# Will this change to a Trainium2 kernel pass its check?

The kernel runs 3 model parts in a row (ditxl, bertb, codegen350) on the 8 cores of one Trainium2 chip. It is written with Tile and Bass and kept as a source tree under src/, which a build step joins into one file. The check builds it, runs it in the instruction-level simulator with the race detector on, and compares the outputs with a reference. The source before the change passes.

## The change

~~~diff
--- a/src/codegen350/mix.py
+++ b/src/codegen350/mix.py
@@ -18,9 +18,9 @@
             same = mask[:].rearrange("p (b h) -> p b h", h=MY_HEADS).unsqueeze(1).broadcast_to([128, BLOCKS, BLOCK_SEQS, MY_HEADS])
             env.nc.vector.tensor_tensor(pm[:, m, :, parity, :, :], w, same, op=MUL)
     turn_blocks(env, "acc", [p4[:, i, :, :, :].rearrange("b r h s -> b (r h s)") for i in range(2 * PAIRS)], 128, put, rows=SEQS)
-def run(env):
+def run(env, role):
     nc, pm = env.nc, env.buf("c_pm")
-    ps = env.bank("acc")[:, 0 : BLOCKS * 16].rearrange("p (n c) -> p n c", c=16)
+    ps = env.bank(role)[:, 0 : BLOCKS * 16].rearrange("p (n c) -> p n c", c=16)
     for m in range(PAIRS):
         for n in range(BLOCKS):
             values = env.buf(f"c_values{n // (BLOCKS // 2)}")[:, n % (BLOCKS // 2), m * 128 : (m + 1) * 128]
--- a/src/common/ffn.py
+++ b/src/common/ffn.py
@@ -30,7 +30,9 @@
         env.pipeline.run(bank, ps, pairs, engine, lambda: copy(view[:, :, m, :], ps.rearrange("p (s t) -> p s t", s=8)), part)
 def total(env, role, parts, n):
     ps = env.bank(role)[:, 0:n]
-    for r in range(8):
+    add(env, ps, parts, range(8))
+    return ps
+def add(env, ps, parts, cores):
+    for r in cores:
         env.nc.tensor.matmul(ps, lhsT=env.buf("ident")[:], rhs=parts[:, r, :], start=r == 0, stop=r == 7)
-    return ps
 
--- a/src/ditxl/ffn.py
+++ b/src/ditxl/ffn.py
@@ -10,8 +10,18 @@
     ffn.down(env, env.buf("d_w_down"), env.buf(f"d_hid{n}"), FFN_K, KT, env.buf(f"d_part{n}")[:], role, rhythm, ms)
 def send(env, n):
     env.exchange.scatter(env.buf(f"in_y{n}")[:], env.buf(f"d_part{n}")[:], "R p S f -> S p R f")
+def by_feature(ps):
+    return ps.rearrange("p (k t) -> p k t", t=OWN)
 def total(env, n, role="row"):
-    return ffn.total(env, role, env.buf(f"in_y{n}"), KT * OWN).rearrange("p (k t) -> p k t", t=OWN)
+    return by_feature(ffn.total(env, role, env.buf(f"in_y{n}"), KT * OWN))
+class Total:
+    def __init__(self, env, n, role):
+        self.env, self.parts, self.ps = env, env.buf(f"in_y{n}"), env.bank(role)[:, 0 : KT * OWN]
+    def first(self):
+        ffn.add(self.env, self.ps, self.parts, range(0, 4))
+    def second(self):
+        ffn.add(self.env, self.ps, self.parts, range(4, 8))
+        return by_feature(self.ps)
 def finish(env, n, ps):
     nc, t = env.nc, env.buf(f"d_t{n}")
     nc.vector.tensor_tensor(t[:], ps, wide(env.buf("d_mod")[:, 5 * KT : 6 * KT]), op=MUL)
--- a/src/ditxl/plan.py
+++ b/src/ditxl/plan.py
@@ -37,7 +37,7 @@
         out += [Buf(f"d_q{h}", (128, TOKENS), BF16, "start", "ffA"), Buf(f"d_k{h}", (128, TOKENS), BF16, "start", "ffA")]
     spans = {
         "A": (("attA", "attA"), ("attA", "oA"), ("oA", "oA"), ("oA", "oA"), ("ffA", "ffA"), ("ffA", "bo")),
-        "B": (("oA", "ffA"), ("ffA", "bx"), ("bx", "bx"), ("bx", "bx"), ("bo", "cx"), ("cout", "cout")),
+        "B": (("oA", "ffA"), ("ffA", "bx"), ("bx", "bx"), ("bx", "bx"), ("bo", "cx"), ("cmix", "cmix")),
     }
     for n, (att, mix, o, norm, ff, y) in spans.items():
         wide = (128, KT, OWN)
@@ -59,7 +59,7 @@
             Buf(f"d_part{n}", (128, 8, KT * OWN), BF16, ff[0], y[0]),
             Buf(f"d_t{n}", wide, F32, y[0], y[0]),
             Buf(f"d_y{n}", wide, BF16, *y),
-            Buf(f"d_rows{n}", (OWN, WIDTH), BF16, *{"A": ("batt", "cx"), "B": ("cout", "cout")}[n]),
+            Buf(f"d_rows{n}", (OWN, WIDTH), BF16, *{"A": ("batt", "cx"), "B": ("cmix", "cout")}[n]),
         ]
     return out
 VECTOR_ROWS = 2 + 2 + 9 + 4 + 1 + 9
--- a/src/schedule.py
+++ b/src/schedule.py
@@ -188,23 +188,26 @@
     c_qkv.spread_queries(env)
     c_qkv.new_score(env)
     c_ffn.up(env, (2,))
+    half_b = ffn.Total(env, "B", "acc")
+    half_b.first()
     env.enter("cscore")
     scores.matmuls(env)
     c_ffn.up(env, (3,))
     env.tables.use(LN_EXP)
     scores.softmax(env)
     down.ffn()
+    sums = half_b.second()
     env.enter("cmix")
     mix.new_value(env)
     mix.turn(env, mix.spread(env))
+    ffn.finish(env, "B", sums)
     c_out.new_share(env, down.halves)
-    mix.run(env)
-    env.enter("cout")
-    c_out.share(env, down.halves)
-    ffn.finish(env, "B", ffn.total(env, "B", "fill"))
+    mix.run(env, "fill")
     out.turn(env, "B", "acc", [env.nc.vector.tensor_copy, env.nc.scalar.copy])
     out.send(env, "B")
     out.store(env, "B", 0)
+    env.enter("cout")
+    c_out.share(env, down.halves)
     c_out.finish(env)
     c_out.store(env)
 
~~~

## Review

The change moves the sum of block B into two halves on bank role "acc", moves ffn.finish and the row turn of B before cout, and gives mix.run the role "fill". The diff shows that between ffn.Total.first and second stand scores.matmuls, c_ffn.up(3), scores.softmax and down.ffn. Hazard one is another tile taking the "acc" bank while the half sum stays open. Which lines in src/ ask for a bank, and with which role?

~~~text
$ grep -rnE 'bank\(|"acc"|roles?\b.*=|banks' src
src/ditxl/mod.py:5:    ps = env.bank("row")[:, 0:KT]
src/ditxl/mod.py:18:        out = env.bank(role)[0:1, 0:step]
src/ditxl/mod.py:26:    view = env.bank(role)[:, 0 : this.chunks * 8].rearrange("p (c r) -> p c r", r=8)
src/ditxl/ffn.py:5:def up(env, n, role="acc", ms=None, later=None):
src/ditxl/ffn.py:9:def down(env, n, role="acc", rhythm="AD", ms=None):
src/ditxl/ffn.py:13:def total(env, n, role="row"):
src/ditxl/ffn.py:14:    return ffn.total(env, role, env.buf(f"in_y{n}"), KT * OWN).rearrange("p (k t) -> p k t", t=OWN)
src/ditxl/qkv.py:12:def features(env, name, half, heads=range(MY_HEADS), rhythm="AD", role="acc"):
src/ditxl/qkv.py:20:def values(env, tiles, rhythm="A", role="fill"):
src/ditxl/qkv.py:23:        ps = env.bank(role)[:, 0:MY_WIDTH]
src/ditxl/ln1.py:34:        turn_blocks(env, "acc", blocks, 128, lambda ps: out.affine(dst, ps, gain[:, KT + k : KT + k + 1], mod[:, k : k + 1]))
src/ditxl/oproj.py:12:    turn_blocks(env, role, [rows[:, k * 128 : (k + 1) * 128] for k in range(KT)], 128, lambda ps: env.nc.vector.tensor_copy(mixT[:], ps), rows=OWN)
src/ditxl/oproj.py:13:def project(env, n, role, between=lambda: None):
src/ditxl/oproj.py:18:        att = env.bank(role)[:, 0 : len(ms) * OWN].rearrange("p (k t) -> p k t", t=OWN)
src/ditxl/oproj.py:27:def norm(env, n, role="row", meanwhile=()):
src/schedule.py:15:ROLES = {"acc": [(b, 1) for b in range(4)], "big": [(0, 2), (2, 2)], "pv": [(4, 1)], "row": [(5, 1)], "fill": [(6, 1), (7, 1)], "duo": [(6, 2), (4, 2)], "six": [(b, 1) for b in (0, 1, 2, 3, 6, 7)]}
src/schedule.py:21:    with tc.sbuf_pool(name="arena", bufs=1) as sbuf, tc.psum_pool(name="banks", bufs=1) as psum:
src/schedule.py:102:    qkv.features(env, "q", 0, [0], "D", "acc")
src/schedule.py:205:    out.turn(env, "B", "acc", [env.nc.vector.tensor_copy, env.nc.scalar.copy])
src/common/warm.py:7:def warm(env, n, role="fill"):
src/common/warm.py:8:    ps = env.bank(role)[:, 0:512]
src/common/outputs.py:2:def rows_of(env, role, y, n_k, tokens, rows, copies, step=5):
src/common/arena.py:53:        self.roles, self.turn = roles, {r: 0 for r in roles}
src/common/arena.py:66:    def bank(self, role, dtype=F32):
src/common/arena.py:67:        banks = self.roles[role]
src/common/arena.py:68:        first, n = banks[self.turn[role] % len(banks)]
src/common/arena.py:69:        self.turn[role] += 1
src/common/arena.py:71:        return self.psum_pool.tile([P, cols], dtype, name=f"{role}{first}", offset=first * BANK_BYTES)
src/common/transposes.py:2:def turn_blocks(env, role, ins, width, copy, rows=P):
src/common/transposes.py:4:    ps = env.bank(role, BF16)
src/common/vectors.py:21:        ps = env.bank(role, BF16)[:, 0 : n + n % 2]
src/common/env.py:8:    def bank(self, role, dtype=None):
src/common/env.py:9:        return self.arena.bank(role) if dtype is None else self.arena.bank(role, dtype)
src/common/linear.py:10:        ps = env.bank(role)[0:length, 0:n]
src/common/attention.py:5:def row_max(env, q, k, negmax, n_keys, tiles=range(Q_TILES), role="big"):
src/common/attention.py:8:        ps = env.bank(role)[:, 0 : chunks * 512].rearrange("p (c n) -> p c n", n=512)
src/common/attention.py:12:def put_max(env, q, negmax, role="row"):
src/common/attention.py:14:    ps = env.bank(role)
src/common/attention.py:21:def weights(env, q, k, p, scale, key_tiles, role="big", pairs=None):
src/common/attention.py:25:        ps = env.bank(role).rearrange("p (c n) -> p c n", n=512)
(67 lines in all)
~~~

The printed part shows the rotation in arena.py lines 66-71 and ROLES at schedule.py line 15: "acc" walks banks 0 to 3, "fill" banks 6 and 7, "big" overlaps 0 to 3. The codegen350 lines were cut off. Which bank requests are in src/codegen350?

~~~text
$ grep -rnE 'bank\(|"(acc|big|pv|row|fill|duo|six)"|role' src/codegen350
src/codegen350/mix.py:20:    turn_blocks(env, "acc", [p4[:, i, :, :, :].rearrange("b r h s -> b (r h s)") for i in range(2 * PAIRS)], 128, put, rows=SEQS)
src/codegen350/mix.py:23:    ps = env.bank("acc")[:, 0 : BLOCKS * 16].rearrange("p (n c) -> p n c", c=16)
src/codegen350/mix.py:40:    turn_blocks(env, "acc", [vp[:].rearrange("b h e -> b (h e)")], 128, copy, rows=SEQS)
src/codegen350/norm.py:29:        turn_blocks(env, "acc", [by_k[:, k, :], by_k[:, k + 1, :]], 128, put)
src/codegen350/ffn.py:10:        project(env, "fill", env.buf("c_w_up"), lambda k, rows: h[:, k, SKIP:], [tiles(MY_HIDDEN)[m]], ks, SEQS, lambda i, ps: evac(m, ps))
src/codegen350/ffn.py:13:        self.env, self.halves = env, [env.bank(role)[0:SEQS, 0:512] for role in ("pv", "row")]
src/codegen350/cache.py:11:        ps, keys = env.bank("fill", BF16)[:, 0:512], env.buf(f"c_keys{n // HALF_BLOCKS}")
src/codegen350/scores.py:8:    ps = env.bank("acc")[:, 0 : SEQS * 4].rearrange("p (b g) -> p b g", g=4)
src/codegen350/scores.py:18:    ps = env.bank("acc")[0:SEQS, 0:256].rearrange("p (i c) -> p i c", i=2)
src/codegen350/qkv.py:7:    ps = env.bank("acc")[0:SEQS, 0 : 3 * MY_WIDTH]
src/codegen350/qkv.py:26:    ps = env.bank("acc")[:, 0 : MY_HEADS * SEQS].rearrange("p (h b) -> p h b", b=SEQS)
src/codegen350/out.py:19:        ps = env.bank("acc")[0:OWN, 0:512]
~~~

The rotation of arena.py lines 66-71 places PSUM tiles at fixed offsets, one tile per request. What do the lines of src/common/arena.py do for SBUF placement, phases and enter?

~~~text
$ cat -n src/common/arena.py | sed -n '1,80p'
1	from dataclasses import dataclass
2	from src.common.types import BF16, F32, P
3	ALIGN = 64
4	BANK_BYTES = 2048
5	@dataclass(frozen=True)
6	class Buf:
7	    name: str
8	    shape: tuple
9	    dtype: object
10	    first: str
11	    last: str
12	    @property
13	    def bytes(self):
14	        n = 4 if self.dtype == F32 else 2
15	        for d in self.shape[1:]:
16	            n *= d
17	        return -(-n // ALIGN) * ALIGN
18	def lay_out(bufs, order):
19	    span = {b.name: (order[b.first], order[b.last]) for b in bufs}
20	    assert len(span) == len(bufs), "two buffers of one name"
21	    length = lambda b: span[b.name][1] - span[b.name][0]
22	    keys = [
23	        lambda b: (-b.bytes, b.name),
24	        lambda b: (-length(b), -b.bytes, b.name),
25	        lambda b: (-b.bytes * (1 + length(b)), b.name),
26	        lambda b: (b.bytes < 4096, -length(b), -b.bytes, b.name),
27	        lambda b: (b.bytes < 4096, span[b.name][0], -b.bytes, b.name),
28	    ]
29	    return min((first_fit(sorted(bufs, key=k), span) for k in keys), key=lambda at: max(at[b.name] + b.bytes for b in bufs))
30	def first_fit(bufs, span):
31	    done, at = [], {}
32	    for b in bufs:
33	        lo, hi = span[b.name]
34	        assert lo <= hi, b.name
35	        busy = sorted((at[c.name], at[c.name] + c.bytes) for c in done if span[c.name][0] <= hi and lo <= span[c.name][1])
36	        pos = 0
37	        for start, end in busy:
38	            if pos + b.bytes <= start:
39	                break
40	            pos = max(pos, end)
41	        at[b.name] = pos
42	        done.append(b)
43	    return at
44	class Arena:
45	    def __init__(self, tc, sbuf_pool, psum_pool, stages, bufs, roles, limit):
46	        self.tc, self.sbuf_pool, self.psum_pool = tc, sbuf_pool, psum_pool
47	        self.order = {s: i for i, s in enumerate(stages)}
48	        self.bufs = {b.name: b for b in bufs}
49	        self.at = lay_out(bufs, self.order)
50	        self.top = max(self.at[b.name] + b.bytes for b in bufs)
51	        assert self.top <= limit, f"the SBUF plan needs {self.top} of {limit} bytes"
52	        self.tiles, self.by_tensor, self.stage = {}, {}, stages[0]
53	        self.roles, self.turn = roles, {r: 0 for r in roles}
54	    def enter(self, stage):
55	        self.stage = stage
56	    def __getitem__(self, name):
57	        b = self.bufs[name]
58	        now = self.order[self.stage]
59	        assert self.order[b.first] <= now <= self.order[b.last], f"{name} used in {self.stage}, planned {b.first}..{b.last}"
60	        if name not in self.tiles:
61	            tile = self.tiles[name] = self.sbuf_pool.tile(list(b.shape), b.dtype, name=name, offset=self.at[name])
62	            self.by_tensor[tile.tensor.name] = tile
63	        return self.tiles[name]
64	    def whole(self, ap):
65	        return self.by_tensor[ap.tensor.name]
66	    def bank(self, role, dtype=F32):
67	        banks = self.roles[role]
68	        first, n = banks[self.turn[role] % len(banks)]
69	        self.turn[role] += 1
70	        cols = n * BANK_BYTES // (2 if dtype == BF16 else 4)
71	        return self.psum_pool.tile([P, cols], dtype, name=f"{role}{first}", offset=first * BANK_BYTES)
~~~

src/common/arena.py lines 66-71 advance "acc" by one bank for each request, and lines 57-59 assert a buffer's span each time it is looked up by name. The first hazard: a fourth "acc" request between half_b and ffn.finish lands on its bank. How many requests do new_value, turn and spread in mix.py make?

~~~text
$ cat -n src/codegen350/mix.py | sed -n '1,45p'
1	from src.codegen350.config import BLOCKS, BLOCK_SEQS, HEAD, MY_HEADS, PAIRS, SEQS
2	from src.codegen350.scores import P_NEW, RECIP, W_NEW
3	from src.common.ordering import side_by_side
4	from src.common.transposes import turn_blocks
5	from src.common.types import MUL
6	def spread(env):
7	    nc, new, p, p4 = env.nc, env.buf("c_new"), env.buf("c_p"), env.buf("c_p4")
8	    for h in range(MY_HEADS):
9	        copies = p[:, :, h, :].unsqueeze(2).broadcast_to([SEQS, 2 * PAIRS, 4, 16])
10	        nc.vector.tensor_scalar_mul(p4[:, :, :, h, :], copies, new[:, RECIP, h : h + 1])
11	    return p4
12	def turn(env, p4):
13	    pm, mask = env.buf("c_pm"), env.buf("mask")
14	    def put(ps):
15	        for i in [parity * PAIRS + m for m in range(PAIRS) for parity in range(2)]:
16	            parity, m = divmod(i, PAIRS)
17	            w = ps[:, i, :].rearrange("p (n b) -> p n b", b=BLOCK_SEQS).unsqueeze(3).broadcast_to([128, BLOCKS, BLOCK_SEQS, MY_HEADS])
18	            same = mask[:].rearrange("p (b h) -> p b h", h=MY_HEADS).unsqueeze(1).broadcast_to([128, BLOCKS, BLOCK_SEQS, MY_HEADS])
19	            env.nc.vector.tensor_tensor(pm[:, m, :, parity, :, :], w, same, op=MUL)
20	    turn_blocks(env, "acc", [p4[:, i, :, :, :].rearrange("b r h s -> b (r h s)") for i in range(2 * PAIRS)], 128, put, rows=SEQS)
21	def run(env):
22	    nc, pm = env.nc, env.buf("c_pm")
23	    ps = env.bank("acc")[:, 0 : BLOCKS * 16].rearrange("p (n c) -> p n c", c=16)
24	    for m in range(PAIRS):
25	        for n in range(BLOCKS):
26	            values = env.buf(f"c_values{n // (BLOCKS // 2)}")[:, n % (BLOCKS // 2), m * 128 : (m + 1) * 128]
27	            rhs = pm[:, m, n, :, :, :].rearrange("p i b h -> p (i b h)")
28	            nc.tensor.matmul(ps[:, n, :], lhsT=values, rhs=rhs, start=m + n == 0, stop=m == PAIRS - 1, skip_group_check=True)
29	    mixT, halves = env.buf("c_mixT"), []
30	    for parity, copy in ((0, nc.vector.tensor_copy), (1, nc.scalar.copy)):
31	        rows = slice(parity * HEAD, (parity + 1) * HEAD)
32	        src = ps[rows, :, parity * 8 : (parity + 1) * 8].rearrange("p n (b h) -> p h n b", h=MY_HEADS)
33	        halves.append(copy(mixT[rows, :, :].rearrange("p h (n b) -> p h n b", b=BLOCK_SEQS), src))
34	    side_by_side(env, *halves)
35	def new_value(env):
36	    nc, new, vp = env.nc, env.buf("c_new"), env.buf("c_vp")
37	    nc.vector.tensor_tensor(new[:, W_NEW, :], new[:, P_NEW, :], new[:, RECIP, :], op=MUL)
38	    nc.vector.tensor_tensor(vp[:], env.buf("c_val")[:], new[:, W_NEW, :].unsqueeze(2).broadcast_to([SEQS, MY_HEADS, HEAD]), op=MUL)
39	    copy = lambda ps: nc.scalar.copy(env.buf("c_vpT")[:], ps[:, 0, :])
40	    turn_blocks(env, "acc", [vp[:].rearrange("b h e -> b (h e)")], 128, copy, rows=SEQS)
~~~

mix.py asks "acc" once in the line 20 turn and once in the line 40 turn. The scores.py requests at lines 8 and 18 are known from the earlier search. The helper turn_blocks also asks for a bank. How many banks does one call of turn_blocks in src/common/transposes.py take?

~~~text
$ cat -n src/common/transposes.py | sed -n '1,30p'
1	from src.common.types import BF16, P
2	def turn_blocks(env, role, ins, width, copy, rows=P):
3	    nc, ident = env.nc, env.buf("ident")
4	    ps = env.bank(role, BF16)
5	    view = ps[0:width, 0 : len(ins) * rows].rearrange("p (n r) -> p n r", r=rows)
6	    for i, block in enumerate(ins):
7	        env.last_matmul = nc.tensor.transpose(view[:, i, :], block, ident[0:rows, 0:rows])
8	    copy(view)
~~~

turn_blocks takes one bank per call, so matmuls, softmax, new_value and turn ask "acc" four times between half_b and ffn.finish, and the fourth lands on the bank of half_b; src/codegen350/ffn.py names "fill", "pv" and "row" in its lines 10 and 13. The fate of an older tile whose bank is taken anew depends on the library, and the pages under docs/ may state the rule. Which lines of docs/ speak of explicit offsets, overlapping tiles, release or a deadlock?

~~~text
$ grep -rnE 'offset=|overlap|[Rr]eleas|[Dd]eadlock' docs
(library or docs, not printed)
~~~

The search pointed to docs/trainium-docs/programming-models/02-tile.md lines 29 to 50, which say that tiles with offsets may overlap and that a first write waits on the earlier tile. What does that page state about a tile used again after another was written over it?

~~~text
$ cat -n docs/trainium-docs/programming-models/02-tile.md | sed -n '28,85p'
(library or docs, not printed)
~~~

02-tile.md line 48 says that the first write of a tile is held until every tile written earlier on those bytes has been used for the last time. So the transposes of mix.turn would wait for ffn.finish. Does src/schedule.py fix the order of instructions per engine or let Tile reorder them?

~~~text
$ cat -n src/schedule.py | sed -n '1,60p'
1	from src import inboxes
2	from src.bertb import attend as b_attend, ffn as b_ffn, oproj as b_oproj, out as b_out, plan as b_plan, qkv as b_qkv
3	from src.codegen350 import cache, ffn as c_ffn, mix, norm, out as c_out, plan as c_plan, qkv as c_qkv, scores
4	from src.common import constants, vectors
5	from src.common.arena import Arena
6	from src.common.env import Env
7	from src.common.exchange import Exchange
8	from src.common.pipeline import Pipeline
9	from src.common.stream import Stream
10	from src.common.tables import LN_EXP, Tables
11	from src.common.warm import build as build_zeros, bufs as zeros_bufs, warm
12	from src.common.types import ACT_QUEUE, DVE_QUEUE, PE_QUEUE
13	from src.ditxl import attend, ffn, ln1, mod, oproj, out, plan, qkv
14	PHASES = ["start", "mod", "qkv", "attA", "oA", "ffA", "bx", "batt", "bo", "bff", "cx", "cqkv", "cscore", "cmix", "cout", "end"]
15	ROLES = {"acc": [(b, 1) for b in range(4)], "big": [(0, 2), (2, 2)], "pv": [(4, 1)], "row": [(5, 1)], "fill": [(6, 1), (7, 1)], "duo": [(6, 2), (4, 2)], "six": [(b, 1) for b in (0, 1, 2, 3, 6, 7)]}
16	SBUF_BYTES = 207 * 1024
17	def run(tc, ins, outs):
18	    bufs = constants.bufs("start", "end") + zeros_bufs("start", "cout") + inboxes.bufs() + plan.bufs() + b_plan.bufs() + c_plan.bufs()
19	    bufs += vectors.bufs("d", plan.VECTOR_ROWS, "start", "qkv", "cout")
20	    bufs += vectors.bufs("b", b_plan.VECTOR_ROWS, "attA", "ffA", "cout") + vectors.bufs("c", c_plan.VECTOR_ROWS, "attA", "ffA", "cscore")
21	    with tc.sbuf_pool(name="arena", bufs=1) as sbuf, tc.psum_pool(name="banks", bufs=1) as psum:
22	        arena = Arena(tc, sbuf, psum, PHASES, bufs, ROLES, SBUF_BYTES)
23	        env = Env(tc, ins, outs, arena)
24	        env.stream, env.vectors, env.tables = Stream(env), vectors.Vectors(env), Tables(env)
25	        env.boxes, env.pipeline = inboxes.dram(tc.nc), Pipeline(env)
26	        landing = [env.buf(b.name) for b in inboxes.bufs()] + list(env.boxes.values())
27	        with Exchange(env, landing, inboxes.PUSHES) as env.exchange, tc.manual_schedule(engines={PE_QUEUE, ACT_QUEUE, DVE_QUEUE}):
28	            dit_to_attention(env)
29	            dit_half_a(env)
30	            bert(env)
31	            codegen(env)
32	def dit_to_attention(env):
33	    plan.first_loads(env)
34	    env.vectors.add("d", plan.vectors(env.ins))
35	    constants.build(env)
36	    constants.build_late(env)
37	    build_zeros(env)
38	    qkv.prepare(env)
39	    env.enter("mod")
40	    mod.silu(env)
41	    env.enter("qkv")
42	    for t in (3, 4):
43	        ln1.stats(env, t)
44	    env.enter("mod")
45	    mod.run(env, 1, "row")
46	    env.enter("qkv")
47	    ln1.act_stats(env, 5)
48	    ln1.scales(env, 1)
49	    for t, engine in ((3, "A"), (4, "D"), (5, "D")):
50	        ln1.scale(env, t, engine)
51	    env.vectors.turn("d", "row")
52	    env.stream.gate(env.last_matmul)
53	    plan.qkv_loads(env)
54	    plan.weight_loads(env)
55	    b_plan.first_weight_loads(env)
56	    mod.spread(env, 1, "row")
57	    mod.first_gain(env)
58	    ln1.turn(env, 1, "DA")
59	    ln1.stats(env, 0)
60	    ln1.stats(env, 1)
~~~

Line 27 puts the PE, ACT and DVE queues under manual_schedule, so the source order of those engines likely stays; the finish reads come after the put of mix.turn. A second hazard is the span assertion of arena.py line 59. Where are the spans of in_y, d_mod and the other buffers of finish set?

~~~text
$ grep -rnE 'Buf\(|def bufs' src
src/ditxl/plan.py:6:def bufs():
src/ditxl/plan.py:8:        Buf("d_cond", (9, 128), BF16, "start", "mod"),
src/ditxl/plan.py:9:        Buf("d_silu", (128, KT), BF16, "mod", "oA"),
src/ditxl/plan.py:10:        Buf("d_tanh", (128, KT), F32, "mod", "mod"),
src/ditxl/plan.py:11:        Buf("d_mod", (128, 6 * KT), F32, "qkv", "cout"),
src/ditxl/plan.py:12:        Buf("d_gain", (128, 6 * KT), F32, "qkv", "cout"),
src/ditxl/plan.py:13:        *(Buf(f"d_x{t}", (128, WIDTH), BF16, "start", "qkv") for t in range(TT)),
src/ditxl/plan.py:14:        Buf("d_xn", (128, TT, WIDTH), BF16, "qkv", "qkv"),
src/ditxl/plan.py:15:        Buf("d_stats", (128, TT, 3, 6), F32, "qkv", "qkv"),
src/ditxl/plan.py:16:        Buf("d_mv", (128, TT, 5), F32, "qkv", "qkv"),
src/ditxl/plan.py:17:        Buf("d_h", (128, KT, TOKENS), BF16, "qkv", "oA"),
src/ditxl/plan.py:18:        Buf("d_w_k", (128, KT, MY_WIDTH), BF16, "start", "qkv"),
src/ditxl/plan.py:19:        Buf("d_w_v", (128, KT, MY_WIDTH), BF16, "start", "attA"),
src/ditxl/plan.py:20:        Buf("d_w_q", (128, KT, MY_WIDTH), BF16, "start", "oA"),
src/ditxl/plan.py:21:        Buf("d_b_v", (1, MY_WIDTH), BF16, "start", "attA"),
src/ditxl/plan.py:22:        Buf("d_v", (128, KEY_TILES, MY_HEADS, HEAD + 1), BF16, "start", "ffA"),
src/ditxl/plan.py:23:        Buf("d_w_o", (128, KT, WIDTH), BF16, "start", "bx"),
src/ditxl/plan.py:24:        Buf("d_w_up", (128, KT, MY_HIDDEN), BF16, "start", "bff"),
src/ditxl/plan.py:25:        Buf("d_w_down", (128, 5, WIDTH), BF16, "start", "cx"),
src/ditxl/plan.py:26:        Buf("d_x_own", (96, WIDTH), BF16, "start", "oA"),
src/ditxl/plan.py:27:        Buf("d_xT_own", (128, KT, 2 * OWN), BF16, "oA", "oA"),
src/ditxl/plan.py:32:            *(Buf(f"d_w_mod{part}_{i}", (128, 3, cols), BF16, "start", last) for i in range(3)),
src/ditxl/plan.py:33:            Buf(f"d_b_mod{part}", (1, cols), BF16, "start", last),
src/ditxl/plan.py:34:            Buf(f"d_mod_row{part}", (1, cols), F32, "mod", last),
src/ditxl/plan.py:37:        out += [Buf(f"d_q{h}", (128, TOKENS), BF16, "start", "ffA"), Buf(f"d_k{h}", (128, TOKENS), BF16, "start", "ffA")]
src/ditxl/plan.py:45:            Buf(f"d_p{n}0", (128, KEY_TILES, 384), BF16, *att),
src/ditxl/plan.py:46:            Buf(f"d_p{n}1", (128, KEY_TILES, 384), BF16, *att),
src/ditxl/plan.py:47:            Buf(f"d_negmax{n}", (128, MY_HEADS, HALF_TT), BF16, *att),
src/ditxl/plan.py:48:            Buf(f"d_recip{n}", (128, MY_HEADS, HALF_TT), F32, *att),
src/ditxl/plan.py:49:            Buf(f"d_mix{n}", (128, HALF_TT, MY_WIDTH), BF16, *mix),
src/ditxl/plan.py:50:            Buf(f"d_mixT{n}", wide, BF16, *o),
src/ditxl/plan.py:51:            Buf(f"d_xb{n}", wide, F32, "oA", o[1]),
src/ditxl/plan.py:52:            Buf(f"d_x2{n}", wide, F32, o[0], y[0]),
src/ditxl/plan.py:53:            Buf(f"d_low{n}", wide, BF16, o[0], norm[1]),
src/ditxl/plan.py:54:            Buf(f"d_c{n}", wide, F32, *norm),
src/ditxl/plan.py:55:            Buf(f"d_sq{n}", wide, BF16, *norm),
src/ditxl/plan.py:56:            Buf(f"d_rstd{n}", (128, OWN), F32, *norm),
src/ditxl/plan.py:57:            Buf(f"d_h2{n}", wide, BF16, norm[0], ff[0]),
src/ditxl/plan.py:58:            Buf(f"d_hid{n}", (128, 5, 384), BF16, *ff),
src/ditxl/plan.py:59:            Buf(f"d_part{n}", (128, 8, KT * OWN), BF16, ff[0], y[0]),
(118 lines in all)
~~~

d_mod and d_gain live from qkv to cout (plan.py lines 11-12), while the span of in_y was cut off; d_x2B and d_partB now end at cmix. What spans does src/inboxes.py give in_yB and the inboxes near it?

~~~text
$ grep -rnE 'in_|Buf\(|PUSH|cqkv|cout' src/inboxes.py
6:PUSHES = 18
8:    out = [Buf(f"in_mod{part}", (8, ditxl.MOD_PARTS[part].cols), F32, "start", "oA") for part in (1, 2)]
9:    for n, last in (("A", "cx"), ("B", "cout")):
11:            Buf(f"in_mix{n}", (ditxl.OWN, 8, ditxl.MY_WIDTH), BF16, "start", last),
12:            Buf(f"in_x{n}", (128, 8, ditxl.KT * ditxl.OWN), BF16, "start", last),
13:            Buf(f"in_y{n}", (128, 8, ditxl.KT * ditxl.OWN), BF16, "start", last),
15:    return out + [Buf(n, (codegen.SEQS, codegen.WIDTH), BF16, "start", "cout") for n in ("in_rows", "in_last")]
~~~

in_yB lives from start to cout (inboxes.py lines 9 and 13), so its use in cqkv and cscore is inside its span. Which buffers and engines does finish in src/ditxl/ffn.py use, and is its first instruction a vector read of the sum?

~~~text
$ cat -n src/ditxl/ffn.py | sed -n '1,35p'
1	from src.common import ffn
2	from src.common.types import ADD, MUL
3	from src.ditxl.config import FFN_K, KT, MY_HIDDEN, OWN
4	from src.ditxl.oproj import wide
5	def up(env, n, role="acc", ms=None, later=None):
6	    h_all = env.buf(f"in_x{n}")[:].rearrange("p r (k t) -> p r k t", k=KT)
7	    bias = lambda m: env.vectors.col("d_b_up", m) if m < 4 else env.vectors.col("d_b_up_rest", 0)
8	    ffn.up(env, env.buf("d_w_up"), h_all, KT, MY_HIDDEN, bias, env.buf(f"d_hid{n}"), role, ms, later)
9	def down(env, n, role="acc", rhythm="AD", ms=None):
10	    ffn.down(env, env.buf("d_w_down"), env.buf(f"d_hid{n}"), FFN_K, KT, env.buf(f"d_part{n}")[:], role, rhythm, ms)
11	def send(env, n):
12	    env.exchange.scatter(env.buf(f"in_y{n}")[:], env.buf(f"d_part{n}")[:], "R p S f -> S p R f")
13	def total(env, n, role="row"):
14	    return ffn.total(env, role, env.buf(f"in_y{n}"), KT * OWN).rearrange("p (k t) -> p k t", t=OWN)
15	def finish(env, n, ps):
16	    nc, t = env.nc, env.buf(f"d_t{n}")
17	    nc.vector.tensor_tensor(t[:], ps, wide(env.buf("d_mod")[:, 5 * KT : 6 * KT]), op=MUL)
18	    nc.vector.tensor_tensor(env.buf(f"d_y{n}")[:], t[:], env.buf(f"d_x2{n}")[:], op=ADD)
~~~

Lines 17-18 show that the first instruction of finish is a vector tensor_tensor that reads the sum into d_tB, then d_yB. The vector order against put is set by manual_schedule. Which lines of 02-tile.md describe manual_schedule and the compile deadlock?

~~~text
$ grep -rnE 'manual_schedule|Deadlock' docs/trainium-docs/programming-models/02-tile.md
(library or docs, not printed)
~~~

02-tile.md line 206, on manual schedules, says that the written order has to be able to run: where the pool slot wanted by one instruction is freed by nothing but a later instruction of the same engine, the build stops with a deadlock. Does the check report that the transposes of mix.turn and ffn.finish wait on each other?

## Verdict

1. Change: the B sum is split on one "acc" tile taken before cscore; ffn.finish reads it after mix.turn; mix.run takes "fill"; row output precedes cout.
2. Before: ffn.total took "fill" and ffn.finish read it at once (schedule.py 204), with no bank request between.
3. PSUM: arena.py 66-71 rotates "acc" over four banks (schedule.py 15). After half_b, requests come from scores.py 8, scores.py 18, mix.py 40 and mix.py 20. codegen350/ffn.py names only "fill" (10) and "pv" and "row" (13). The fourth request, in mix.turn, returns to half_b's bank.
4. Wait: 02-tile.md line 48 makes its first transpose wait for the last use of half_b, the vector tensor_tensor at ditxl/ffn.py 17.
5. Order: manual_schedule (schedule.py 27) holds the DVE order. The put of mix.turn (mix.py 19) is on vector and written before finish; it needs the transposes. Transposes wait for finish, finish stands behind put, put waits for transposes: a cycle across PE and vector, in which none of the three can start.
6. Spans: in_yB reaches cout (inboxes.py 9, 13) and d_mod reaches cout (plan.py 11), so the assertion of arena.py 59 does not fire on these.
7. Open: the landing wait of in_yB in exchange.scatter was not read; the cycle in 5 does not depend on it. SBUF offsets were not computed.

Forecast: deadlock.

## The check

~~~text
tile_stack_ditxl_bertb_codegen350.py: 46 modules, 1544 lines
E   concourse.bass_interp.DeadlockException: Deadlock detected!
E   Tile acc0_3679 (needed by I-3680, InstMatmult from src/common/transposes.py:7) is waiting for a slot of tag 'offset=0 bytes=2048 bufs=1 align_bytes=32' of pool 'banks' (bufs=1); all of that tag's slots are held by acc0_3527.
E   If the tiles on a line above must be live at the same time, raise bufs= for their tag or give some of them another tag.
E   If tiles on the same bytes must be live at the same time, give one of them other bytes, for example with offset= or a larger ring window.
Core 0 deadlocked waiting for tile slot acc0_3679 (space=PSUM, bytes=262144, tag=Some("offset=0 bytes=2048 bufs=1 align_bytes=32_banks_98")) in I-3680
(cores stuck: [0]; every core's waits and its program are in check.log)
1 failed
~~~

## Finding the cause

The check confirmed the forecast: acc0_3679, needed by a transpose at transposes.py line 7, waits for the slot of acc0_3527. The owner of each tile is still to be shown. Which source lines does check.log give for these two tiles and for the waiting instructions?

~~~text
$ grep -rnE 'acc0_3527|acc0_3679|I-3680|I-3528' check.log
3:Core 0, ins I-3681, InstMatmult from src/common/transposes.py:7 deadlocked waiting for instruction I-3680, InstMatmult from src/common/transposes.py:7 to start in instruction I-3681
5:Core 0, ins I-3682, InstMatmult from src/common/transposes.py:7 deadlocked waiting for instruction I-3680, InstMatmult from src/common/transposes.py:7 to start in instruction I-3682
7:Core 0, ins I-3683, InstMatmult from src/common/transposes.py:7 deadlocked waiting for instruction I-3680, InstMatmult from src/common/transposes.py:7 to start in instruction I-3683
9:Core 0, ins I-3684, InstMatmult from src/common/transposes.py:7 deadlocked waiting for instruction I-3680, InstMatmult from src/common/transposes.py:7 to start in instruction I-3684
13:Core 0, ins I-3685, InstMatmult from src/common/transposes.py:7 deadlocked waiting for instruction I-3680, InstMatmult from src/common/transposes.py:7 to start in instruction I-3685
19:Core 0, ins I-3686, InstMatmult from src/common/transposes.py:7 deadlocked waiting for instruction I-3680, InstMatmult from src/common/transposes.py:7 to start in instruction I-3686
24:Core 0, ins I-3687, InstMatmult from src/common/transposes.py:7 deadlocked waiting for instruction I-3680, InstMatmult from src/common/transposes.py:7 to start in instruction I-3687
32:Core 0, ins I-3688, InstTensorTensor from src/codegen350/mix.py:19 deadlocked waiting for instruction I-3680, InstMatmult from src/common/transposes.py:7 to complete in instruction I-3688
40:Core 0, ins I-3689, InstTensorTensor from src/codegen350/mix.py:19 deadlocked waiting for instruction I-3680, InstMatmult from src/common/transposes.py:7 to complete in instruction I-3689
49:Core 0, ins I-3690, InstTensorTensor from src/codegen350/mix.py:19 deadlocked waiting for instruction I-3680, InstMatmult from src/common/transposes.py:7 to complete in instruction I-3690
59:Core 0, ins I-3691, InstTensorTensor from src/codegen350/mix.py:19 deadlocked waiting for instruction I-3680, InstMatmult from src/common/transposes.py:7 to complete in instruction I-3691
70:Core 0, ins I-3692, InstTensorTensor from src/codegen350/mix.py:19 deadlocked waiting for instruction I-3680, InstMatmult from src/common/transposes.py:7 to complete in instruction I-3692
82:Core 0, ins I-3693, InstTensorTensor from src/codegen350/mix.py:19 deadlocked waiting for instruction I-3680, InstMatmult from src/common/transposes.py:7 to complete in instruction I-3693
95:Core 0, ins I-3694, InstTensorTensor from src/codegen350/mix.py:19 deadlocked waiting for instruction I-3680, InstMatmult from src/common/transposes.py:7 to complete in instruction I-3694
109:Core 0, ins I-3695, InstTensorTensor from src/codegen350/mix.py:19 deadlocked waiting for instruction I-3680, InstMatmult from src/common/transposes.py:7 to complete in instruction I-3695
[cut]
~~~

Lines 32 to 109 show the eight tensor_tensor of mix.py line 19 (I-3688 to I-3695) waiting for transpose I-3680; no line with the writer of acc0_3527 was shown. Does check.log list the finish reads of ditxl/ffn.py or the matmuls of common/ffn.py among the waiting instructions?

~~~text
$ grep -rnE 'ins I-[0-9]+, .*from src/(ditxl/ffn|common/ffn)\.py.*|^.*I-369[67]: ' check.log
123:Core 0, ins I-3697, InstTensorTensor from src/ditxl/ffn.py:27 deadlocked waiting for instruction I-3695, InstTensorTensor from src/codegen350/mix.py:19 to start in instruction I-3697
124:Core 0, ins I-3699, InstTensorTensor from src/ditxl/ffn.py:28 deadlocked waiting for instruction I-3697, InstTensorTensor from src/ditxl/ffn.py:27 to complete in instruction I-3699
2348:Core 0, ins I-3800, InstTensorCopy from src/codegen350/mix.py:33 deadlocked waiting for instruction I-3699, InstTensorTensor from src/ditxl/ffn.py:28 to start in instruction I-3800
2373:Core 0, ins I-3804, InstMatmult from src/common/transposes.py:7 deadlocked waiting for instruction I-3699, InstTensorTensor from src/ditxl/ffn.py:28 to complete in instruction I-3804
2375:Core 0, ins I-3805, InstMatmult from src/common/transposes.py:7 deadlocked waiting for instruction I-3699, InstTensorTensor from src/ditxl/ffn.py:28 to complete in instruction I-3805
2377:Core 0, ins I-3806, InstMatmult from src/common/transposes.py:7 deadlocked waiting for instruction I-3699, InstTensorTensor from src/ditxl/ffn.py:28 to complete in instruction I-3806
2380:Core 0, ins I-3807, InstMatmult from src/common/transposes.py:7 deadlocked waiting for instruction I-3699, InstTensorTensor from src/ditxl/ffn.py:28 to complete in instruction I-3807
2384:Core 0, ins I-3808, InstMatmult from src/common/transposes.py:7 deadlocked waiting for instruction I-3699, InstTensorTensor from src/ditxl/ffn.py:28 to complete in instruction I-3808
2395:Core 0, ins I-3811, InstMatmult from src/common/transposes.py:7 deadlocked waiting for instruction I-3699, InstTensorTensor from src/ditxl/ffn.py:28 to complete in instruction I-3811
2397:Core 0, ins I-3812, InstMatmult from src/common/transposes.py:7 deadlocked waiting for instruction I-3699, InstTensorTensor from src/ditxl/ffn.py:28 to complete in instruction I-3812
2399:Core 0, ins I-3813, InstMatmult from src/common/transposes.py:7 deadlocked waiting for instruction I-3699, InstTensorTensor from src/ditxl/ffn.py:28 to complete in instruction I-3813
2402:Core 0, ins I-3814, InstMatmult from src/common/transposes.py:7 deadlocked waiting for instruction I-3699, InstTensorTensor from src/ditxl/ffn.py:28 to complete in instruction I-3814
2789:Core 0, ins I-4991, BassTilePoolBoundary (release boundary of pool banks) from src/schedule.py:21 deadlocked waiting for instruction I-3697, InstTensorTensor from src/ditxl/ffn.py:27 to complete in instruction I-4991
2960:Core 0, ins I-4992, BassTilePoolBoundary (release boundary of pool arena) from src/schedule.py:21 deadlocked waiting for instruction I-3697, InstTensorTensor from src/ditxl/ffn.py:27 to complete in instruction I-4992
3062:Core 0, ins I-4992, BassTilePoolBoundary (release boundary of pool arena) from src/schedule.py:21 deadlocked waiting for instruction I-3699, InstTensorTensor from src/ditxl/ffn.py:28 to complete in instruction I-4992
[cut]
~~~

Whether half_b could sit on "fill" depends on the rotation of that role between half_b and finish. How many banks does one call of project take in src/common/linear.py, and how does tiles split a width?

~~~text
$ grep -rnE . src/common/linear.py
1:from src.common.types import P
2:def tiles(n, size=P):
3:    return [(s, min(size, n - s)) for s in range(0, n, size)]
4:def accumulate(env, out, pairs):
5:    last = len(pairs) - 1
6:    for i, (lhsT, rhs) in enumerate(pairs):
7:        env.last_matmul = env.nc.tensor.matmul(out, lhsT=lhsT, rhs=rhs, start=i == 0, stop=i == last)
8:def project(env, role, w, x, outs, ks, n, finish):
9:    for i, (start, length) in enumerate(outs):
10:        ps = env.bank(role)[0:length, 0:n]
11:        accumulate(env, ps, operands(w, x, start, length, ks))
12:        finish(i, ps)
13:def operands(w, x, start, length, ks):
14:    return [(w[0:rows, k, start : start + length], x(k, rows)) for k, rows in ks]
~~~

Lines 123-124 of check.log show the finish read I-3697 (ditxl/ffn.py 27) waiting for the put I-3695, and linear.py lines 9-10 take one bank per tile, so c_ffn.up((3,)) takes one "fill" bank. Does the check pass when half_b takes its tile from "fill" instead of "acc"?

The message names acc0_3679, whose first write is transpose I-3680 of mix.turn, waiting for the bank held by acc0_3527. By the rotation in arena.py that is the tile of half_b: after it "acc" is asked at scores.py 8, scores.py 18, mix.py 40 and mix.py 20, and the fourth request returns to the same one of four banks. The tile is freed by its last use, the vector read I-3697 at ditxl/ffn.py 27. Under manual_schedule that read stands behind the puts I-3688 to I-3695 (mix.py 19), which wait for the transposes: a cycle. The change set it off with ffn.Total(env, "B", "acc"), read only after mix.turn.

~~~diff
--- a/src/schedule.py
+++ b/src/schedule.py
@@ -188,7 +188,7 @@
     c_qkv.spread_queries(env)
     c_qkv.new_score(env)
     c_ffn.up(env, (2,))
-    half_b = ffn.Total(env, "B", "acc")
+    half_b = ffn.Total(env, "B", "fill")
     half_b.first()
     env.enter("cscore")
     scores.matmuls(env)
~~~

The check likely passes. After half_b, "fill" is asked by c_ffn.up((3,)), which takes the other of the two banks, and then by mix.run, which returns to half_b's bank but is written after ffn.finish on every engine. The early output of B is kept.

~~~text
tile_stack_ditxl_bertb_codegen350.py: 46 modules, 1544 lines
Relative error of output 0 in the simulator: 2.297e-03
Relative error of output 1 in the simulator: 4.240e-03
Relative error of output 2 in the simulator: 5.763e-03
1 passed
~~~

## Why

In the changed schedule.py, half_b takes an "acc" bank, and its sum is last read by ffn.finish, written after mix.turn. "acc" rotates over four banks; requests at scores.py 8, scores.py 18, mix.py 40 and mix.py 20 follow, so the fourth, in mix.turn, returns to half_b's bank. Its first transpose, I-3680, waits for the slot held by acc0_3527, half_b's tile by that rotation (no printed line names its writer). The finish read I-3697 stands behind the puts I-3688 to I-3695 of mix.py 19, and these wait for I-3680: a cycle. With half_b on "fill", the sole edit, the check passed.

In these versions the build stopped where the bank of B's sum was requested again ahead of ffn.finish, and the check passed where no such request stood between the sum's tile and ffn.finish.

Read before the verdict: src/common/arena.py:1-80, src/codegen350/mix.py:1-45, src/common/transposes.py:1-30, docs/trainium-docs/programming-models/02-tile.md:28-85, src/schedule.py:1-60, src/ditxl/ffn.py:1-35.
